# Will this change to a Trainium2 kernel pass its check?

The kernel runs 3 model parts in a row (fastc, vitl, phimoe) on the 8 cores of one Trainium2 chip. It is written with Tile and Bass and kept as a source tree under src/, which a build step joins into one file. The check builds it, runs it in the instruction-level simulator with the race detector on, and compares the outputs with a reference. The source before the change passes.

## The change

~~~diff
--- a/src/common/exchange.py
+++ b/src/common/exchange.py
@@ -14,20 +14,31 @@
     def gather(self, m, *moves):
         sems = [next(self.sems) for _ in moves]
         for arm in m.tc.SwitchCoreId([mybir.EngineType.Pool], n=128):
-            chip, rank = arm.logical // 8 * 8, arm.logical % 8
-            peers = [get_cc_xor_peer_info(chip + r, r) for r in range(1, 8)]
+            rank = arm.logical % 8
             if not rank:
                 self.cc.wait_entry_barrier(synchronizes=[out for out, _ in moves])
             for sem, (out, src) in zip(sems, moves):
                 if rank:
-                    to = peers[rank - 1]
-                    self.cc.remote_dma(out[:, rank, :], src, remote_sem=sem, pid=to.peer_pid, routing_id=to.peer_routing_id, dma_engine_mask=to.peer_dma_mask)
+                    self.cc.remote_dma(out[:, rank, :], src, remote_sem=sem, **route(arm, 0))
                 else:
-                    self.cc.wait_inc(sem, sum(p.peer_dma_mask.bit_count() for p in peers), acquire=[out])
+                    inc = sum(route(arm, r)["dma_engine_mask"].bit_count() for r in range(1, 8))
+                    self.cc.wait_inc(sem, inc, acquire=[out])
+    def from_core(self, m, rank, out, src):
+        sem = next(self.sems)
+        for arm in m.tc.SwitchCoreId([mybir.EngineType.Pool], n=128):
+            if arm.logical % 8 == rank:
+                for r in (0, 1, 2, 3, 4, 5, 6, 7):
+                    self.cc.remote_dma(out, src, remote_sem=sem, **route(arm, r))
+            else:
+                self.cc.wait_entry_barrier(synchronizes=[out])
+            self.cc.wait_inc(sem, route(arm, rank)["dma_engine_mask"].bit_count(), acquire=[out])
 @contextmanager
 def opened(m, outs, sends, stream=None):
     with m.tc.collective(replica_groups=EVERYONE, shared_outs=outs, sems=sends, stream=stream) as cc:
         yield Opened(cc)
+def route(arm, rank):
+    to = get_cc_xor_peer_info(arm.logical, arm.logical % 8 ^ rank)
+    return dict(pid=to.peer_pid, routing_id=to.peer_routing_id, dma_engine_mask=to.peer_dma_mask)
 def on_core_0(m, engine):
     for arm in m.tc.SwitchCoreId([engine], n=128):
         if arm.logical % 8 == 0:
--- a/src/phimoe/state.py
+++ b/src/phimoe/state.py
@@ -15,7 +15,7 @@
         self.flag = at("ph_flag", [128, 1], F32)
         self.avg = at("ph_avg", [128, 128], BF16)
         self.last_send = at("ph_last_send", [128, 8, ROWS], BF16)
-        self.last_got = at("ph_last_got", [128, 8, 8 * ROWS], BF16)
+        self.last_got = at("ph_last_got", [128, 8, ROWS], BF16)
         self.last_hid = at("ph_last_hid", [128, 4, ROWS], BF16)
         self.last_x = at("ph_last_x", [128, 8 * ROWS], F32)
         self.share = at("ph_share", [128, 8 * ROWS], BF16)
--- a/src/schedule.py
+++ b/src/schedule.py
@@ -31,15 +31,15 @@
     with opened(m, [f.V[:, :, 0:64]], 3, "values") as cc:
         values(m, f)
         cc.send(*values_to_heads(f))
-    stream.start(4, 5, 6, behind=(f.kT, f.V))
+    stream.start(4, 5, 6, 7, behind=(f.kT, f.V))
     with opened(m, [f.mix_got[0:84, :, :]], 1) as cc:
         fc_attend.attend(m, f)
         cc.send(fc_attend.to_owners(f))
     load_small(m, f, v, h)
-    stream.start(7, 8, 9, behind=(f.mix_got,))
+    stream.start(8, 9, behind=(f.mix_got,))
     with opened(m, [c[:, :, :, :] for c in v.c_all], 2) as cc:
         conv(m, f)
-        stream.start(10, 11)
+        stream.start(10)
         ffn(m, f, f.x, "f2", f.f2up, f.f2down, Fold(m, v), then_out(m, f), 5, now=(0,))
         turn_out(m, f, 0)
         cc.send(to_next(f, v, 0))
@@ -50,9 +50,9 @@
 def vitl(m, f, v, h, stream, y0_all):
     turn_bias(m, v)
     enter(m, v)
-    stream.start(12, 13, behind=v.c_all)
+    stream.start(11, 12, behind=v.c_all)
     aside(m, (), *to_rows(f, y0_all))
-    stream.start(14)
+    stream.start(13, 14)
     v.load_late(m, y0_all)
     with opened(m, [v.mix_got[:, :, :]], 1) as cc:
         vl_attend.attend(m, v)
@@ -61,9 +61,9 @@
     prepare(m, h)
     stream.start(16, behind=(v.mix_got,))
     own = Own(m, v)
-    with opened(m, [h.last_got[:, :, :]], 1) as cc:
+    with opened(m, [h.last_got[:, :, :]], 1, "last") as cc:
         project(m, v, h)
-        cc.send(last_to_all(h))
+        last_to_all(m, h, cc)
     with opened(m, [h.shares[:, :, :]], 1) as cc:
         last_mlp(m, v, h, own)
         cc.send(shares_to_all(h))
--- a/src/vitl/last.py
+++ b/src/vitl/last.py
@@ -4,14 +4,13 @@
 from src.vitl.config import SLOPE
 def last_mlp(m, v, h, own):
     nc, pe, act, dve, rows = m.nc, m.pe, m.act, m.dve, slice(LAST, LAST + ROWS)
-    got = h.last_got[:, 7, :].rearrange("p (k t) -> p k t", t=ROWS)
     with section(m, "vl_last") as done:
         own.begin(done)
         own.up(8)
         ps = [m.arena.bank(6)[:, ROWS * j : ROWS * j + ROWS] for j in range(4)]
         for j in range(4):
             for k in range(8):
-                last = nc.tensor.matmul(ps[j], lhsT=v.up[0][:, k, 128 * j : 128 * j + 128], rhs=got[:, k, :], start=k == 0, stop=k == 7)
+                last = nc.tensor.matmul(ps[j], lhsT=v.up[0][:, k, 128 * j : 128 * j + 128], rhs=h.last_got[:, k, :], start=k == 0, stop=k == 7)
         act.wait(pe.did(last))
         for j in range(4):
             hid = act.did(nc.scalar.activation(out=h.last_hid[:, j, :], in_=ps[j], func=ACT.Silu, scale=SLOPE, bias=v.b_up[:, j : j + 1]))
--- a/src/vitl/project.py
+++ b/src/vitl/project.py
@@ -1,6 +1,5 @@
 from src.common.consts import add_row
 from src.common.engines import section
-from src.common.exchange import to_all
 from src.common.names import ALU
 from src.common.norms import Turner, in_turn
 from src.common.warm import keep_warm
@@ -47,6 +46,6 @@
         done.act = [v.mixT, v.cols.cols]
         done.dve = [v.mixT, v.cols.cols, v.xb, v.b_down, *s.own(), *s.xn, m.arena.pairs[2]]
         done.pool = [s.rstd, s.mv, m.const.half]
-def last_to_all(h):
-    return to_all(h.last_got[:, :, :], h.last_send[:, :, :].rearrange("p k t -> p (k t)"), "R p f -> S p R f")
+def last_to_all(m, h, cc):
+    cc.from_core(m, 7, h.last_got[:, :, :], h.last_send[:, :, :])
 
~~~

## Review

The diff replaces the all-to-all of last_got with Opened.from_core and renumbers stream.start calls. This read asks how src/common/exchange.py sets up the collectives, semaphores and gather that from_core copies.

~~~text
$ cat -n src/common/exchange.py | sed -n '1,70p'
1	from contextlib import contextmanager
2	from concourse import mybir
3	from concourse.replica_groups import get_cc_xor_peer_info
4	from src.common.engines import whole
5	from src.common.names import EVERYONE
6	class Opened:
7	    def __init__(self, cc):
8	        self.cc, self.sems = cc, iter(cc.sems)
9	    def send(self, *moves):
10	        for out, src, kind, pattern, sizes in moves:
11	            sem = next(self.sems)
12	            inc = self.cc.remote_dma_broadcast_einops(out, src, remote_sem=sem, sizes=sizes, exact_deps=True, **{kind: pattern})
13	            self.cc.wait_inc(sem, inc, acquire=[out])
14	    def gather(self, m, *moves):
15	        sems = [next(self.sems) for _ in moves]
16	        for arm in m.tc.SwitchCoreId([mybir.EngineType.Pool], n=128):
17	            chip, rank = arm.logical // 8 * 8, arm.logical % 8
18	            peers = [get_cc_xor_peer_info(chip + r, r) for r in range(1, 8)]
19	            if not rank:
20	                self.cc.wait_entry_barrier(synchronizes=[out for out, _ in moves])
21	            for sem, (out, src) in zip(sems, moves):
22	                if rank:
23	                    to = peers[rank - 1]
24	                    self.cc.remote_dma(out[:, rank, :], src, remote_sem=sem, pid=to.peer_pid, routing_id=to.peer_routing_id, dma_engine_mask=to.peer_dma_mask)
25	                else:
26	                    self.cc.wait_inc(sem, sum(p.peer_dma_mask.bit_count() for p in peers), acquire=[out])
27	@contextmanager
28	def opened(m, outs, sends, stream=None):
29	    with m.tc.collective(replica_groups=EVERYONE, shared_outs=outs, sems=sends, stream=stream) as cc:
30	        yield Opened(cc)
31	def on_core_0(m, engine):
32	    for arm in m.tc.SwitchCoreId([engine], n=128):
33	        if arm.logical % 8 == 0:
34	            yield
35	def aside(m, behind, *moves):
36	    with opened(m, [out for out, *_ in moves], len(moves), "aside") as cc:
37	        if behind:
38	            m.nc.gpsimd.keepalive_nop([m.nc.gpsimd.lower_ap(whole(t)) for t in behind])
39	        cc.send(*moves)
40	def in_written_order(m):
41	    return m.tc.manual_schedule(engines={mybir.EngineType.Pool, mybir.EngineType.SP})
42	def to_all(out, src, pattern, **sizes):
43	    return out, src, "repeat", pattern, sizes or None
44	def swap(out, src, pattern, **sizes):
45	    return out, src, "rearrange", pattern, sizes or None
~~~

The gather takes its semaphores from cc.sems, waits the entry barrier on rank 0 and sends to it from other ranks. This grep asks where the library defines remote_dma, wait_inc, wait_entry_barrier and the xor peer helper.

~~~text
$ grep -rnE 'def (remote_dma|wait_inc|wait_entry_barrier|get_cc_xor_peer_info|collective|remote_dma_broadcast_einops|SwitchCoreId)\b' lib/concourse
(library or docs, not printed)
~~~

src/schedule.py line 64 opens the last_got collective without a stream; the change adds "last". The grep pointed to lib/concourse/tile.py lines 952, 1108, 1200 and 2266 for the calls. This read asks what remote_dma requires and orders. Open hazards: the xor peer to itself, barrier count, stream weights moved earlier, shrunken last_got.

~~~text
$ cat -n lib/concourse/tile.py | sed -n '1105,1184p'
(library or docs, not printed)
~~~

This read asks how wait_entry_barrier behaves in lib/concourse/tile.py.

~~~text
$ cat -n lib/concourse/tile.py | sed -n '1185,1264p'
(library or docs, not printed)
~~~

The earlier grep pointed to lib/concourse/replica_groups.py line 551 for get_cc_xor_peer_info. This read asks whether an xor distance of 0 is accepted and whether the mask depends on the sender.

~~~text
$ cat -n lib/concourse/replica_groups.py | sed -n '500,579p'
(library or docs, not printed)
~~~

remote_dma carries the entry barrier wait where it is the collective's first operation in its basic block, and the xor helper computes the mask from both ends without refusing distance 0 in those lines. The count in from_core is the bits of the route from the receiver back to core 7. Pieces 7, 11 and 13 move to another stream.start call. This grep asks where the pieces and their memory are set in src/common/stream.py and beside it.

~~~text
$ grep -rnE 'stream|Stream' src
src/vitl/state.py:8:    def __init__(self, m, stream):
src/vitl/state.py:34:        self.raw, self.folded = (stream.place(n, 6, b, k, 384) for n, b, k in (("vl_raw", 0, 8), ("vl_folded", 6144, 4)))
src/vitl/state.py:36:        stream.load("vl_raw", 6, self.raw, [(self.raw[:, :, 128 * j : 128 * j + 128], i["vitl_w_" + k].rearrange("(k p) n -> p k n", p=128))
src/vitl/state.py:38:        self.wo = stream.add("vl_wo", 7, 0, i["vitl_w_o"])
src/vitl/state.py:40:        self.up, self.down = ([stream.place(f"vl_{n}{j}", s + j, 0, 8, 1024) for j in range(4)] for n, s in (("up", 8), ("down", 12)))
src/vitl/state.py:43:            stream.load(f"vl_up{j}", 8 + j, self.up[j], [(self.up[j][:, :, 512 * a : 512 * a + 512], up[:, :, m.ds(first[a] * 512, 512)]) for a in range(2)])
src/vitl/state.py:44:            stream.load(f"vl_down{j}", 12 + j, self.down[j], [(self.down[j][:, 4 * a : 4 * a + 4, :], down[:, m.ds(first[a] * 4, 4), :]) for a in range(2)])
src/schedule.py:3:from src.common.stream import Stream
src/schedule.py:25:def fastc(m, f, v, h, stream):
src/schedule.py:26:    start(m, f, stream)
src/schedule.py:34:    stream.start(4, 5, 6, behind=(f.kT, f.V))
src/schedule.py:39:    stream.start(7, 8, 9, behind=(f.mix_got,))
src/schedule.py:42:        stream.start(10, 11)
src/schedule.py:50:def vitl(m, f, v, h, stream, y0_all):
src/schedule.py:53:    stream.start(12, 13, behind=v.c_all)
src/schedule.py:55:    stream.start(14)
src/schedule.py:62:    stream.start(16, behind=(v.mix_got,))
src/schedule.py:70:    stream.start(17, 15, 18, behind=(h.shares,))
src/schedule.py:98:    stream = Stream(m)
src/schedule.py:99:    f, v, h = Fastc(m, stream), Vitl(m, stream), Phimoe(m, stream)
src/schedule.py:102:        fastc(m, f, v, h, stream)
src/schedule.py:103:        phimoe(m, v, h, vitl(m, f, v, h, stream, y0_all))
src/common/stream.py:7:class Stream:
src/common/exchange.py:28:def opened(m, outs, sends, stream=None):
src/common/exchange.py:29:    with m.tc.collective(replica_groups=EVERYONE, shared_outs=outs, sems=sends, stream=stream) as cc:
src/phimoe/state.py:7:    def __init__(self, m, stream):
src/phimoe/state.py:51:        self.wq = stream.add_at("ph_wq", 16, None, i["phimoe_w_q"])
src/phimoe/state.py:52:        self.wk, self.wv, self.wo = (stream.add_at("ph_w" + c, s, RING_AT + b, i["phimoe_w_" + c]) for c, s, b in (("k", 17, 0), ("v", 17, 4096), ("o", 18, 8192)))
src/fastc/start.py:3:from src.common.stream import hold
src/fastc/start.py:18:def load_rest(m, f, done, stream):
src/fastc/start.py:21:    stream.emit(done, 0, 1)
src/fastc/start.py:28:    stream.emit(done, 2, 3)
src/fastc/start.py:39:def start(m, f, stream):
src/fastc/start.py:48:        load_rest(m, f, done, stream)
src/fastc/state.py:9:    def __init__(self, m, stream):
src/fastc/state.py:48:        add = stream.add
~~~

The stream grep placed vl_raw and vl_folded at piece 6, vl_wo at 7, vl_up at 8 to 11 and vl_down at 12 to 15. This read asks which fastc tiles and pieces src/fastc/state.py lays down, for the earlier start of 7 and the later starts of 11 and 13.

~~~text
$ cat -n src/fastc/state.py | sed -n '1,75p'
1	from src.common.columns import Columns
2	from src.common.names import BF16, F32
3	from src.common.norms import Norm
4	from src.fastc.config import GROUPS, HALO, OWN, ROWS, TAPS, WINDOW
5	KEYS_EARLY = ["g_f1", "b_f1", "b_f1up"]
6	KEYS = ["g_a", "b_a", "g_c", "b_c", "b_pw1", "g_dw", "b_dw", "g_f2", "b_f2", "b_f2up"]
7	ROW_KEYS = ["b_f1down", "b_v", "b_o", "b_pw1", "b_pw2", "b_f2down"]
8	class Fastc:
9	    def __init__(self, m, stream):
10	        at, i = m.arena.at, m.ins
11	        v = lambda k: i["fastc_" + k]
12	        self.early = Columns(m, "fc_early", [(k, v(k)) for k in KEYS_EARLY])
13	        self.late = Columns(m, "fc", [(k, v(k)) for k in KEYS], spare=8)
14	        self.taps = Columns(m, "fc_taps", [("taps", v("taps").rearrange("j f -> (j f)"))])
15	        self.rows = at("fc_bias_rows", [128, 2, 512], BF16)
16	        self.row_at = {k: (32 * (j % 4), j // 4) for j, k in enumerate(ROW_KEYS)}
17	        self.bc = {k: at("fc_bc_" + k, [ROWS, 512], BF16) for k in ("g_out", "b_out")}
18	        self.x = at("fc_x", [ROWS, GROUPS, 512], F32)
19	        self.norm = Norm(m, "fc_n", ROWS, GROUPS, 512)
20	        self.hT = at("fc_hT", [128, GROUPS, 4, ROWS], BF16)
21	        self.diag = at("fc_diag", [128, 4, TAPS, 128], BF16)
22	        self.angles = at("fc_angles", [80, 2, 2, 32], BF16)
23	        self.trig = at("fc_trig", [80, 2, 2, 4, 32], BF16)
24	        self.trigT = at("fc_trigT", [128, 2, OWN], BF16)
25	        self.rot = at("fc_rot", [128, 128], BF16)
26	        self.mask = at("fc_mask", [128, 2], F32)
27	        self.xin = at("fc_xin", [ROWS, GROUPS, 512], BF16)
28	        self.hid = at("fc_hid", [128, GROUPS, 16, ROWS], BF16)
29	        self.raw = at("fc_raw", [128, 2, 320], BF16)
30	        self.straight = at("fc_straight", [128, 2, 2 * OWN], BF16)
31	        self.turned = at("fc_turned", [128, 2, 2 * OWN], BF16)
32	        self.wqk = at("fc_wqk", [128, 4, 8, 2, 64], BF16)
33	        self.qk = at("fc_qk", [128, 8, OWN], BF16)
34	        self.v = [at(f"fc_v{j}", [80, 8, 64], BF16) for j in range(2)]
35	        self.qT = at("fc_qT", [128, HALO + 1280 + HALO], BF16)
36	        self.kT = at("fc_kT", [128, 1280], BF16)
37	        self.V = at("fc_V", [128, 10, 66], BF16)
38	        self.rest = at("fc_rest", [128, 2, 128], BF16)
39	        self.PT = [at(f"fc_PT{j}", [128, 10 * WINDOW + 48], BF16) for j in range(2)]
40	        self.part = at("fc_part", [128, 10, 2], F32)
41	        self.rinv = at("fc_rinv", [ROWS, 4], F32)
42	        self.mix_send = at("fc_mix_send", [ROWS, 8, GROUPS, 64], BF16)
43	        self.mix_got = at("fc_mix_got", [128, GROUPS, 512], BF16)
44	        self.gate = at("fc_gate", [128, 4, WINDOW], F32)
45	        self.u = at("fc_u", [128, 4, 224], BF16)
46	        self.y0 = [at(f"fc_y0{j}", [ROWS, 512], BF16) for j in range(2)]
47	        self.cT = [at(f"fc_cT{j}", [128, 4, 80], BF16) for j in range(2)]
48	        add = stream.add
49	        self.f1up = [add(f"f1up{j}", 0, 4096 * j, v("w_f1up")[:, 512 * j : 512 * j + 512]) for j in range(4)]
50	        self.f1down = [add(f"f1down{j}", 1, 4096 * j, v("w_f1down")[512 * j : 512 * j + 512, :]) for j in range(4)]
51	        self.wq, self.wk, self.wv, self.wo = (add("fc_w" + c, 2, 4096 * j, v("w_" + c)) for j, c in enumerate("qkvo"))
52	        self.pw1, self.pw2 = add("pw1", 3, 0, v("w_pw1")), add("pw2", 3, 8192, v("w_pw2"))
53	        self.f2up = [add("f2up", 4, 0, v("w_f2up"))]
54	        self.f2down = [add("f2down", 5, 0, v("w_f2down"))]
55	    def cols(self, key, k=0):
56	        return (self.early if key in KEYS_EARLY else self.late)(key, k)
57	    def qk_bias(self, h):
58	        c = self.late.n - 8 + h
59	        return self.late.cols[:, c : c + 1]
60	    def gate_bias(self, t):
61	        return self.cols("b_pw1", 4 + t)
62	    def row_in(self, key):
63	        p, c = self.row_at[key]
64	        return self.rows[p : p + 1, c, :]
65	    def row(self, key):
66	        p, c = self.row_at[key]
67	        return self.rows[:, c, :], p // 32
~~~

The earlier grep pointed to lib/concourse/tile.py line 2266 for tc.collective. This read asks what the stream argument, entry barrier and semaphores mean there.

~~~text
$ cat -n lib/concourse/tile.py | sed -n '2266,2345p'
(library or docs, not printed)
~~~

wait_inc stands at lib/concourse/tile.py line 727 by the earlier grep. This read asks whether that wait is tied to one increment count and what acquire orders.

~~~text
$ cat -n lib/concourse/tile.py | sed -n '715,794p'
(library or docs, not printed)
~~~

By the docstring of _collective_alloc, every further stream on equal replica groups allocates, on first use, barrier semaphores of its own (two sets with alternate_barrier_sems), each taking an id and a Pool register that are not freed. lib/concourse/tile.py line 2623 was named for SwitchCoreId by the earlier grep. What do its arms and joins order?

~~~text
$ cat -n lib/concourse/tile.py | sed -n '2623,2702p'
(library or docs, not printed)
~~~

The switch text says the join brings each lane, collective slots included, to its maximum over the arms. Which lines of src/ use last_got, last_send, gather, arena.on, SwitchCoreId, in_written_order or pick a stream?

~~~text
$ grep -rnE 'last_got|last_send|\.gather\(|arena\.on\(|SwitchCoreId|on_core_0|in_written_order|opened\(|aside\(|RING_AT|def on\b|def at\b|wait_inc' src
src/vitl/last.py:7:    got = h.last_got[:, 7, :].rearrange("p (k t) -> p k t", t=ROWS)
src/vitl/last.py:18:        done.at(pe.now(), h.last_got, v.up[0])
src/vitl/project.py:43:        sent = dve.did(nc.vector.tensor_copy(out=h.last_send[:, :, :], in_=v.hT[:, :, LAST : LAST + ROWS]))
src/vitl/project.py:44:        done.at(sent, h.last_send)
src/vitl/project.py:51:    return to_all(h.last_got[:, :, :], h.last_send[:, :, :].rearrange("p k t -> p (k t)"), "R p f -> S p R f")
src/vitl/state.py:5:from src.common.memory import RING_AT, SLOT
src/vitl/state.py:35:        self.low = m.arena.on("vl_low", [128, 384], F32, RING_AT + 6 * SLOT + 9216)
src/schedule.py:1:from src.common.exchange import aside, in_written_order, on_core_0, opened
src/schedule.py:28:    with opened(m, [f.qT[0:64, :], f.kT[0:64, :]], 2) as cc:
src/schedule.py:31:    with opened(m, [f.V[:, :, 0:64]], 3, "values") as cc:
src/schedule.py:35:    with opened(m, [f.mix_got[0:84, :, :]], 1) as cc:
src/schedule.py:40:    with opened(m, [c[:, :, :, :] for c in v.c_all], 2) as cc:
src/schedule.py:54:    aside(m, (), *to_rows(f, y0_all))
src/schedule.py:57:    with opened(m, [v.mix_got[:, :, :]], 1) as cc:
src/schedule.py:64:    with opened(m, [h.last_got[:, :, :]], 1) as cc:
src/schedule.py:67:    with opened(m, [h.shares[:, :, :]], 1) as cc:
src/schedule.py:79:    with opened(m, [h.mix_all[:, :, :]], 1) as cc:
src/schedule.py:83:    with opened(m, [y1[0][0]], 1, "aside") as cc:
src/schedule.py:85:        cc.gather(m, y1[0])
src/schedule.py:86:    with opened(m, [h.y2_all[:, :], y1[1][0], y1[2][0]], 3) as cc:
src/schedule.py:89:        cc.gather(m, (y2_of_all(h), h.y2[:, :]), y1[1], y1[2])
src/schedule.py:90:    for _ in on_core_0(m, SP):
src/schedule.py:101:    with in_written_order(m):
src/common/arena.py:1:from src.common.memory import FIXED_AT, PLAN, RING_AT, SLAB, SLOT, verify
src/common/arena.py:10:    def at(self, name, shape, dtype):
src/common/arena.py:16:    def on(self, name, shape, dtype, offset):
src/common/arena.py:17:        assert RING_AT <= offset < FIXED_AT + SLOT
src/common/engines.py:22:    def at(self, tick, *tensors):
src/common/stream.py:2:from src.common.memory import RING, RING_AT, SLOT
src/common/stream.py:15:        return self.m.arena.on(name, [128, k, n], BF16, RING_AT + (slot % RING) * SLOT + inner)
src/common/stream.py:17:        t = self.m.arena.at(name, [128, src.shape[0] // 128, src.shape[1]], BF16) if offset is None else self.m.arena.on(name, [128, src.shape[0] // 128, src.shape[1]], BF16, offset)
src/common/memory.py:5:RING_AT, SLOT, RING = 61_440, 16_384, 8
src/common/memory.py:6:FIXED_AT = RING_AT + RING * SLOT
src/common/memory.py:98:    "ph_last_send": (59392, "project", "mlp"),
src/common/memory.py:100:    "ph_last_got": (27648, "project", "mlp"),
src/common/memory.py:142:        assert hi <= RING_AT or lo >= FIXED_AT + SLOT and hi <= SLAB, name
src/common/exchange.py:13:            self.cc.wait_inc(sem, inc, acquire=[out])
src/common/exchange.py:16:        for arm in m.tc.SwitchCoreId([mybir.EngineType.Pool], n=128):
src/common/exchange.py:26:                    self.cc.wait_inc(sem, sum(p.peer_dma_mask.bit_count() for p in peers), acquire=[out])
src/common/exchange.py:28:def opened(m, outs, sends, stream=None):
(51 lines in all)
~~~

PLAN keeps fixed tiles out of the ring bytes, and ph_last_got stays at 27648 with fewer bytes. src/schedule.py line 101 opens in_written_order for Pool and SP. Which later collectives and gathers follow the new switch, and in which written order?

~~~text
$ cat -n src/schedule.py | sed -n '72,112p'
72	def phimoe(m, v, h, own):
73	    store = m.nc.sync.dma_start
74	    rows = m.outs[1][:, :].rearrange("(r p) f -> p r f", p=128)
75	    def y1_out(i):
76	        cols = slice(PIECES[i][0], PIECES[i][0] + PIECES[i][1])
77	        store(out=rows[:, 0, cols], in_=v.y1[i][:, :])
78	        store(out=rows[:, 1:8, cols], in_=h.y1_all[i][:, 1:8, :])
79	    with opened(m, [h.mix_all[:, :, :]], 1) as cc:
80	        ph_attend.attend(m, h, own)
81	        cc.send(mix_to_all(h))
82	    y1 = [(h.y1_all[i][:, :, :], v.y1[i][:, :]) for i in range(3)]
83	    with opened(m, [y1[0][0]], 1, "aside") as cc:
84	        rest(m, v, own, 32 - own.k)
85	        cc.gather(m, y1[0])
86	    with opened(m, [h.y2_all[:, :], y1[1][0], y1[2][0]], 3) as cc:
87	        leave(m, h, own)
88	        rest(m, v, own, 32)
89	        cc.gather(m, (y2_of_all(h), h.y2[:, :]), y1[1], y1[2])
90	    for _ in on_core_0(m, SP):
91	        y1_out(0)
92	        store(out=m.outs[2][:, 0:256], in_=h.y2[:, :])
93	        store(out=m.outs[2][:, 256:2048], in_=h.y2_all[:, 256:2048])
94	        y1_out(1)
95	        y1_out(2)
96	def run(m):
97	    y0_all = m.nc.dram_tensor("y0_all", [1280, 512], BF16)
98	    stream = Stream(m)
99	    f, v, h = Fastc(m, stream), Vitl(m, stream), Phimoe(m, stream)
100	    m.arena.check()
101	    with in_written_order(m):
102	        fastc(m, f, v, h, stream)
103	        phimoe(m, v, h, vitl(m, f, v, h, stream, y0_all))
~~~

The last lines showed Pool and SP in written order, with the mix_all and gather collectives after the new switch. Mask symmetry, Pool registers and own-core sends stay unproved. Does the changed kernel pass the check with those three points open?

## Verdict

1. Alteration: core 7 alone sends last_send to eight cores on stream "last"; last_got shrinks and weight loads move.
2. Values: the old layout put source 7 at index 7 and last.py read that part; the new tile has the same k and t order.
3. Bytes: last_got stays at 27648, smaller. Slot 7 lies inside the ring, from which PLAN tiles are barred (memory.py line 142); piece 11 shares slot 3 with pw1 and pw2 and starts later, piece 13 shares slot 5 with f2down and starts after ffn.
4. Entry: each receiver waits the barrier, and a first remote_dma carries that wait (tile.py lines 1136 and 1206). The new stream has its own barrier semaphores, so a send that does not tie all cores leaves the default stream's counts alone.
5. Counts: each receiver gets one send. wait_inc permits totals that differ by arm, and the join pads to the largest. The count uses the reverse route's mask; its symmetry was not proved, likely equal. The changed gather has the same reversal; the gather before the change counted the senders' own routes.
6. Own-core send and a fourth Pool register: open, likely accepted.
7. Order: Pool follows the written order (schedule.py line 101); the writing of last_send precedes the switch, the matmuls follow it, so no cycle was found. Heaviest risk: the mask count, weighed as likely harmless.

Forecast: passes.

## The check

~~~text
tile_stack_fastc_vitl_phimoe.py: 39 modules, 1861 lines
Relative error of output 0 in the simulator: 3.694e-03
Relative error of output 1 in the simulator: 4.542e-03
Relative error of output 2 in the simulator: 5.673e-03
1 passed
~~~

## What the pass rests on

The changed kernel passed with output errors of 3.694e-03, 4.542e-03 and 5.673e-03, so the three open points did no harm to this check. The private stream is a candidate for the choice that matters. Where does lib/concourse describe bodies whose transfers do not tie all cores?

~~~text
$ grep -rnE 'tie every core|tie all|before its own|counts? for the barrier|SemaphoreRace' lib/concourse
(library or docs, not printed)
~~~

The grep named tile.py lines 623, 827 and 2364 for this matter, and SemaphoreRace in race_detector.pyi; it did not show whether such a body is refused. What do the lines around 623 in lib/concourse/tile.py say of consecutive barriers in one stream?

~~~text
$ cat -n lib/concourse/tile.py | sed -n '596,660p'
(library or docs, not printed)
~~~

By lines 617 to 624, collectives that differ in stream, though on equal replica groups, do not share barrier semaphores. Those lines did not show a refusal of a body that does not tie every core. What does the check report when the last_got collective returns to the default stream?

The private stream "last" gives the last_got collective its own barrier semaphores. Core 7 alone sends, so a receiver's arrival depends on core 7 having passed the barrier and not on the other receivers having passed it. In the default stream the next ready signal, for shares, can then reach a slow core's barrier semaphore while that core still waits for the last_got barrier, where it counts in place of another core's earlier signal. The kernel should fail with a semaphore race on the barrier semaphore of the default stream.

~~~diff
--- a/src/schedule.py
+++ b/src/schedule.py
@@ -61,7 +61,7 @@
     prepare(m, h)
     stream.start(16, behind=(v.mix_got,))
     own = Own(m, v)
-    with opened(m, [h.last_got[:, :, :]], 1, "last") as cc:
+    with opened(m, [h.last_got[:, :, :]], 1) as cc:
         project(m, v, h)
         last_to_all(m, h, cc)
     with opened(m, [h.shares[:, :, :]], 1) as cc:
~~~

The build likely succeeds, and the run then stops with a SemaphoreRace that names a barrier semaphore, since a shares signal is not ordered with a receiver's wait for the last_got barrier.

~~~text
tile_stack_fastc_vitl_phimoe.py: 39 modules, 1861 lines
E   concourse.bass_interp.WorkerRaceCondition: Worker process crashed during simulation: 1 (exit code 1), 2 (exit code 1), 3 (exit code 1), 4 (exit code 1), 5 (exit code 1), 6 (exit code 1), 7 (exit code 1)
E   Worker 1 raised bass_rust.SemaphoreRace: Pool (I-3037) waits for semaphore $255 monotonic_255 >= 80, which can be met by core 1 (I-2930) (incremented it to 66), core 0 (I-2930) (incremented it to 68), core 2 (I-2930) (incremented it to 70), core 7 (I-2930) (incremented it to 72), core 5 (I-2930) (incremented it to 74), core 3 (I-2930) (incremented it to 76), core 4 (I-2930) (incremented it to 78), core 6 (I-2930) (incremented it to 80) and also by core 7 (I-2930) (incremented it to 72), core 5 (I-2930) (incremented it to 74), core 3 (I-2930) (incremented it to 76), core 4 (I-2930) (incremented it to 78), core 6 (I-2930) (incremented it to 80), core 1 (I-3390) (incremented it to 82), core 2 (I-3390) (incremented it to 84), core 7 (I-3390) (incremented it to 86): on hardware the wait may pass after either.
E   (The other workers' errors are in this exception's `raised`, and on stderr.)
1 failed
~~~

## Why

In src/schedule.py the changed kernel opens last_got in stream "last" and shares in the default one. By the docstring of TileCollectiveContext in lib/concourse/tile.py, collectives that differ in stream, though on equal replica groups, do not share barrier semaphores. Core 7 alone sends, so a receiver's arrival does not show that the other receivers have passed the barrier. With "last" alone removed, the run ended in a SemaphoreRace: core 0's Pool wait for monotonic_255 >= 80 could be met by I-2930 from all eight cores, or with I-3390, likely the shares ready signal, from cores 1, 2 and 7 in place of three of those. No run isolates the single sender. In these runs the last_got exchange held in the default stream as an all-to-all, failed there with core 7 alone sending, and held so in its own stream.

Read before the verdict: src/common/exchange.py:1-70, lib/concourse/tile.py:1105-1184, lib/concourse/tile.py:1185-1264, lib/concourse/replica_groups.py:500-579, src/fastc/state.py:1-75, lib/concourse/tile.py:2266-2345, lib/concourse/tile.py:715-794, lib/concourse/tile.py:2623-2702, src/schedule.py:72-112.
